# Will this change to a Trainium2 kernel pass its check?

The kernel runs 3 model parts in a row (gpt2xl, stablelm, starcoder3) on the 8 cores of one Trainium2 chip. It is written with Tile and Bass and kept as a source tree under src/, which a build step joins into one file. The check builds it, runs it in the instruction-level simulator with the race detector on, and compares the outputs with a reference. The source before the change passes.

## The change

~~~diff
--- a/src/gpt2xl/attention.py
+++ b/src/gpt2xl/attention.py
@@ -5,8 +5,7 @@
 from src.gpt2xl.config import DH, HEADS, HW
 BANK_KEYS = 512
 def head(core, h):
-    low, high = slice(0, DH), slice(DH, 2 * DH)
-    return ((core.sb("qk0")[low, :], core.sb("k0")[:]), (core.sb("qk0")[high, :], core.sb("k21")[high, :]), (core.sb("qk1")[low, :], core.sb("k21")[low, :]))[h]
+    return core.sb(f"q{h}"), core.sb("k01" if h < 2 else "k2")
 def scores(core, i, h, bank):
     nc, n = core.nc, (i + 1) * P
     q, k = head(core, h)
--- a/src/gpt2xl/head24.py
+++ b/src/gpt2xl/head24.py
@@ -2,7 +2,7 @@
 from src.common.cost import act, dve, product
 from src.common.softmax import weights
 from src.common.weave import On, Side, Take
-from src.gpt2xl.config import A, B, DH, KT, krows
+from src.gpt2xl.config import A, B, DH, KT
 BANK_KEYS = 512
 def project(core, c):
     nc, g, w, n = core.nc, core.vec["gh"], core.sb("w24"), c.own
@@ -14,8 +14,7 @@
     acc = core.ps(bank, [P, n])
     yield On("pe", KT * product(n))
     for k in range(KT):
-        r = krows(k)
-        nc.tensor.matmul(acc[:], lhsT=w[0:r, k, 0:P], rhs=own[0:r, k, :], start=k == 0, stop=k == KT - 1)
+        nc.tensor.matmul(acc[:], lhsT=w[:, k, 0:P], rhs=own[:, k, :], start=k == 0, stop=k == KT - 1)
     yield Side("dve", dve(n))
     nc.vector.tensor_scalar(qk[:], acc[:], g.col("qk24"), core.sb("qscale")[:, 1:2], ALU.add, ALU.mult)
     core.give(bank)
@@ -23,8 +22,7 @@
     acc = core.ps(bank, [n, DH])
     yield On("pe", KT * product(DH))
     for k in range(KT):
-        r = krows(k)
-        nc.tensor.matmul(acc[:], lhsT=own[0:r, k, :], rhs=w[0:r, k, P : P + DH], start=k == 0, stop=k == KT - 1)
+        nc.tensor.matmul(acc[:], lhsT=own[:, k, :], rhs=w[:, k, P : P + DH], start=k == 0, stop=k == KT - 1)
     yield On("dve", dve(DH))
     nc.vector.tensor_copy(out=v[:], in_=acc[:])
     core.give(bank)
@@ -60,7 +58,7 @@
     yield On("pe", len(blocks) * product(DH))
     for j, (x, r, _) in enumerate(blocks):
         nc.tensor.matmul(mix[:], lhsT=pt[0 : x.own, j, :], rhs=core.sb(f"v24_{x.name}")[:, r, :], start=j == 0, stop=j == len(blocks) - 1)
-    out, outT = core.sb(f"mix24_{c.name}", [n, DH]), core.sb(f"mix24T_{c.name}", [DH, n])
+    out, outT = core.sb(f"mix24_{c.name}", [n, DH]), core.sb(f"mix24T_{c.name}")
     yield On("dve", 150 + dve(DH))
     nc.vector.reciprocal(sm[:, 4:5], sm[:, 4:5])
     nc.vector.tensor_scalar(out[:], mix[:], sm[:, 4:5], None, ALU.mult)
@@ -70,6 +68,6 @@
     yield On("pe", product(P))
     nc.tensor.transpose(t[:], out[:], core.consts.ident[0:n, 0:n])
     yield On("dve", dve(n))
-    nc.vector.tensor_scalar(outT[:], t[:], g.col("v24", 0, DH), None, ALU.add)
+    nc.vector.tensor_scalar(outT[0:DH, :], t[:], g.col("v24", 0, DH), None, ALU.add)
     core.give(bank)
 
--- a/src/gpt2xl/loads.py
+++ b/src/gpt2xl/loads.py
@@ -23,7 +23,11 @@
     pool.memset(table[DH:P, 1::2], 1.0)
     pool.tensor_copy(out=core.sb("parity", [P, 1], F32)[:], in_=table[:, core.own("gpsimd", 1)])
 def clear(core):
-    core.nc.vector.memset(core.sb("wo", [P, KT, DP])[:, :, D:DP], 0.0)
+    wo = core.sb("wo", [P, KT, DP])
+    core.nc.vector.memset(wo[:, :, D:DP], 0.0)
+    core.nc.vector.memset(wo[DH:P, KT - 1, 0:D], 0.0)
+    for c in (A, B):
+        core.nc.vector.memset(core.sb(f"mix24T_{c.name}", [P, c.own])[DH:P, :], 0.0)
     for name in ("x_own", *(f"xn{i}" for i in range(4))):
         core.nc.gpsimd.memset(core.sb(name, [96 if name == "x_own" else P, DP])[:, D:DP], 0.0)
 def rows(core, tiles):
@@ -41,7 +45,7 @@
 def query_vectors(core):
     q, k = (given(core)[f"b_{n}"][core.own("scalar", HW)] for n in "qk")
     core.vec["gq"] = Vectors(core, "gq", [
-        ("qk0", 1, [(0, 0, q[0:P])]), ("qk1", 1, [(0, 0, q[P:HW]), (0, DH, k[0:DH])]), ("qk2", 1, [(0, 0, k[DH:HW])]),
+        ("qk0", 1, [(0, 0, q[0:P])]), ("qk1", 1, [(0, 0, k[0:P])]), ("qk2", 1, [(0, 0, q[P:HW]), (0, DH, k[P:HW])]),
     ], core.nc.scalar, core.nc.vector)
 def head_vectors(core):
     v = given(core)
@@ -56,12 +60,14 @@
     core.vec["g2"] = Vectors(core, "g2", [(n, FT if n == "b_up" else KT, split(v[n], P)) for n in ("g_m", "b_m", "b_up", "b_down")], core.nc.gpsimd)
 def queries_keys(core):
     nc, w = core.nc, core.sb("wqk", [P, KT, 2 * HW])
+    for t in (w, core.sb("wv", [P, KT, HW]), core.sb("w24", [P, KT, HW])):
+        nc.gpsimd.memset(t[LAST:P, KT - 1, :], 0.0)
     for i, n in enumerate("qk"):
         tiles_in(lambda out, in_: nc.sync.dma_start(out=out, in_=in_), w[:, :, i * HW : (i + 1) * HW], core.ins[f"{LAYER}w_{n}"][:, core.own("sync", HW)])
 def values(core):
-    tiles_in(lambda out, in_: core.nc.sync.dma_start(out=out, in_=in_), core.sb("wv", [P, KT, HW])[:], core.ins[LAYER + "w_v"][:, core.own("sync", HW)])
+    tiles_in(lambda out, in_: core.nc.sync.dma_start(out=out, in_=in_), core.sb("wv")[:], core.ins[LAYER + "w_v"][:, core.own("sync", HW)])
 def head24(core, n):
-    i, w24 = "qkv".index(n), core.sb("w24", [P, KT, HW])
+    i, w24 = "qkv".index(n), core.sb("w24")
     tiles_in(lambda out, in_: core.nc.sync.dma_start(out=out, in_=in_), w24[:, :, i * DH : (i + 1) * DH], core.ins[f"{LAYER}w_{n}"][:, HEADS * 8 * DH : D])
 def outputs(core):
     wo, src, quarter = core.sb("wo"), core.ins[LAYER + "w_o"], D // 4
@@ -75,9 +81,12 @@
     return core.stream.load(tile, [main, (tile[0:last, full, 0:cols], src[full * P : full * P + last, :])], urgent)
 def mlp(core):
     up = core.sb("wup", [P, KT, F])
+    core.nc.vector.memset(up[LAST:P, KT - 1, :], 0.0)
     return mlp_part(core, up, "w_up", KT - 1, F, LAST, True)
 def mlp_down(core):
     dn = core.sb("wdn", [P, FT, DP])
     core.nc.vector.memset(dn[:, :, D:DP], 0.0)
+    for rows in (slice(F % P, 2 * (F % P)), slice(2 * (F % P), P)):
+        core.nc.vector.memset(dn[rows, FT - 1, 0:D], 0.0)
     return mlp_part(core, dn, "w_down", FT - 1, D, F % P, False)
 
--- a/src/gpt2xl/mlp.py
+++ b/src/gpt2xl/mlp.py
@@ -3,7 +3,7 @@
 from src.common.gemm import gemm
 from src.common.norm import norm
 from src.common.weave import Either, Gap, On, Side, Wait
-from src.gpt2xl.config import A, B, EPS, FT, KT, LAST, frows, krows
+from src.gpt2xl.config import A, B, EPS, FLAST, FT, KT, LAST, frows
 from src.gpt2xl.qkv import tokens_of
 GELU_SET = "gelu_apprx_tanh_and_others"
 def norm2(core, c):
@@ -21,6 +21,9 @@
 def up(core, c, late):
     nc, g, h, w = core.nc, core.vec["g2"], tokens_of(core, "h2", c), core.sb("wup")
     hid = core.sb(f"hid_{c.name}", [P, FT, c.n])
+    yield On("dve", 400)
+    for rows in (slice(FLAST, 2 * FLAST), slice(2 * FLAST, P)):
+        nc.vector.memset(hid[rows, FT - 1, :], 0.0)
     def gelu(m, src):
         r = frows(m)
         core.use_table(GELU_SET)
@@ -33,7 +36,7 @@
             yield Side("act", act(c.n))
             gelu(m, ps)
         core.give(bank)
-    yield from gemm(core, c.banks, FT, KT, c.n, lambda m, k: w[0 : krows(k), k, m * P : m * P + frows(m)], lambda k: h[0 : krows(k), :, k, :], evacuate, frows)
+    yield from gemm(core, c.banks, FT, KT, c.n, lambda m, k: w[:, k, m * P : m * P + frows(m)], lambda k: h[:, :, k, :], evacuate, frows)
     if late:
         for i in B.tiles:
             yield Wait(f"soft{i}")
@@ -52,8 +55,8 @@
             core.copy(engine, to[:, :, m, :], ps.rearrange("p (s t) -> p s t", t=c.own))
             core.give(bank)
         def lhsT(m, k, first=first):
-            return w[0 : frows(k), k, (first + m) * P : (first + m + 1) * P]
-        yield from gemm(core, c.banks, last - first, FT, c.n, lhsT, lambda k: hid[0 : frows(k), k, :], evacuate)
+            return w[:, k, (first + m) * P : (first + m + 1) * P]
+        yield from gemm(core, c.banks, last - first, FT, c.n, lhsT, lambda k: hid[:, k, :], evacuate)
         core.weave.done[f"made{part}_{c.name}"] = core.weave.now
         yield Gap(dve(c.n))
         name = f"part{part}_{c.name}"
--- a/src/gpt2xl/oproj.py
+++ b/src/gpt2xl/oproj.py
@@ -1,13 +1,12 @@
 from src.common.core import ALU, BANK, F32, P
 from src.common.cost import dve, product
 from src.common.weave import On, Take
-from src.gpt2xl.config import DH, KT
+from src.gpt2xl.config import KT
 def passes(core, c):
     got = core.sb(f"got_{c.name}")[:].rearrange("p (r two) (j t) -> p r two j t", two=2, j=2)
     thirds = core.sb(f"thirds_{c.name}", [P, 4, c.own])
     core.nc.vector.tensor_tensor(thirds[:], got[:, :, 0, 1, :], got[:, :, 1, 1, :], ALU.add)
-    out = [(P, r, got[:, r // 2, r % 2, 0, :]) for r in range(8)] + [(P, 8 + r, thirds[:, r, :]) for r in range(4)]
-    return out + [(DH, 12, core.sb(f"mix24T_{c.name}")[:])]
+    return [*((r, got[:, r // 2, r % 2, 0, :]) for r in range(8)), *((8 + r, thirds[:, r, :]) for r in range(4)), (12, core.sb(f"mix24T_{c.name}")[:])]
 def project(core, c):
     nc, w, n = core.nc, core.sb("wo"), c.own
     x2, res = core.sb(f"x2_{c.name}", [P, KT, n], F32), core.sb("xres")
@@ -16,11 +15,11 @@
     for first in range(0, KT, each):
         bank = yield Take(c.banks)
         open_sums.append((range(first, min(KT, first + each)), bank, core.ps(bank, [P, each, n])))
-    for i, (rows, tile, mix) in enumerate(todo):
+    for i, (tile, mix) in enumerate(todo):
         for tiles, _, acc in open_sums:
             yield On("pe", len(tiles) * product(n))
             for m in tiles:
-                lhsT = w[0:rows, tile, m * P : (m + 1) * P]
+                lhsT = w[:, tile, m * P : (m + 1) * P]
                 nc.tensor.matmul(acc[:, m - tiles[0], :], lhsT=lhsT, rhs=mix, start=not i and m == tiles[0], stop=i == len(todo) - 1, skip_group_check=True)
     for tiles, bank, acc in open_sums:
         at = slice(tiles[0], tiles[-1] + 1)
--- a/src/gpt2xl/plan.py
+++ b/src/gpt2xl/plan.py
@@ -6,7 +6,7 @@
     "wo": (KT * DP * 2, "start", "o_b"), "wup": (KT * F * 2, "ld_mlp", "up_b"), "wdn": (FT * DP * 2, "ld_mlp", "down_b"),
     "x_own": (DP * 2, "start", "own"), "xres": (KT * 96 * 4, "own", "o_b"),
     "h1_a": (KT * A.n * 2, "ln1", "a_in"), "h1_b": (KT * B.n * 2, "ln1_b", "b_in"),
-    "qk0": (T * 2, "qkv_a", "attn_b"), "qk1": (T * 2, "qkv_a", "attn_b"), "qk2": (T * 2, "qkv_a", "attn_b"), "k0": (T * 2, "qkv_a", "attn_b"), "k21": (T * 2, "qkv_a", "attn_b"),
+    "q0": (T * 2, "start", "attn_b"), "q1": (T * 2, "start", "attn_b"), "q2": (T * 2, "start", "attn_b"), "k01": (T * 2, "qkv_a", "attn_b"), "k2": (T * 2, "qkv_a", "attn_b"),
     "v": (6 * HW * 2, "qkv_a", "attn_b"),
     "gap": ((7 * B.own + B.n) * 4, "start", "attn_a"), "parities": (32, "start", "attn_a"),
     "k24_a": (A.n * 2, "start", "mix24_b"), "v24_a": (8 * 64 * 2, "start", "mix24_b"), "k24_b": (B.n * 2, "start", "mix24_b"), "v24_b": (8 * 64 * 2, "start", "mix24_b"),
@@ -32,7 +32,7 @@
         f"h1own_{n}": (own, f"h24_{n}", f"h24_{n}"), f"qk24_{n}": (2 * c.own, f"h24_{n}", f"mix24_{n}"), f"v24o_{n}": (128, f"h24_{n}", f"mix24_{n}"),
         f"mask24_{n}": (2 * c.n, "start", f"mix24_{n}"), f"p24_{n}": (2 * (c.first + c.n), f"mix24_{n}", f"mix24_{n}"),
         f"pt24_{n}": (16 * c.own * 2, f"mix24_{n}", f"mix24_{n}"), f"sm24_{n}": (32, f"mix24_{n}", f"mix24_{n}"), f"mix24_{n}": (128, f"mix24_{n}", f"mix24_{n}"),
-        f"mix24T_{n}": (2 * c.own, f"mix24_{n}", f"o_{n}"), f"mixT_{n}": (2 * c.n * 2, f"attn_{n}", f"o_{n}"),
+        f"mix24T_{n}": (2 * c.own, "start", f"o_{n}"), f"mixT_{n}": (2 * c.n * 2, f"attn_{n}", f"o_{n}"),
         f"x2_{n}": (2 * own, f"o_{n}", f"down_{n}"), f"thirds_{n}": (4 * c.own * 2, f"o_{n}", f"o_{n}"), f"c_{n}": (2 * own, norm, norm), f"sq_{n}": (2 * own, norm, norm),
         f"st_{n}": (3 * c.own * 4, norm, norm), f"h2own_{n}": (own, norm, f"up_{n}"),
         f"hid_{n}": (FT * c.n * 2, f"up_{n}", f"down_{n}"), 
--- a/src/gpt2xl/qkv.py
+++ b/src/gpt2xl/qkv.py
@@ -1,46 +1,55 @@
 from src.common.core import ACT, ALU, F32, P
 from src.common.cost import act, copies, dve, product
-from src.common.gemm import gemm
+from src.common.gemm import BURST
 from src.common.weave import Either, On, Take
-from src.gpt2xl.config import DH, HW, KT, SCALE, T, krows
+from src.gpt2xl.config import DH, HW, KT, SCALE, T
 def tokens_of(core, name, c):
     return core.sb(f"{name}_{c.name}")[:].rearrange("p r (k t) -> p r k t", t=c.own)
+LOW, HIGH, ALL = slice(0, DH), slice(DH, P), slice(0, P)
 def first_scales(core):
     s = core.sb("qscale", [P, 6], F32)
-    core.nc.vector.memset(s[:, 0:2], SCALE)
-    core.nc.vector.memset(s[DH:P, 1:2], 1.0)
-    core.nc.vector.memset(s[:, 2:3], 1.0)
+    for rows, m, scale in ((ALL, 0, SCALE), (ALL, 1, 1.0), (LOW, 2, SCALE), (HIGH, 2, 1.0)):
+        core.nc.vector.memset(s[rows, m : m + 1], scale)
+    for h, zeros in enumerate((HIGH, LOW, HIGH)):
+        core.nc.vector.memset(core.sb(f"q{h}", [P, T])[zeros, :], 0.0)
 def scales(core):
     s = core.sb("qscale")
     yield On("dve", 200)
     core.nc.vector.tensor_tensor(s[:, 3:6], core.vec["gq"].cols[:, 0:3], s[:, 0:3], ALU.mult)
-def read(core, engine, m, out, ps):
+def read(core, engine, m, rows, out, ps):
     s = core.sb("qscale")
+    bias, scale = s[rows, 3 + m : 4 + m], s[rows, m : m + 1]
     if engine == "act":
-        core.nc.scalar.activation(out, ps, ACT.Identity, bias=s[:, 3 + m : 4 + m], scale=s[:, m : m + 1])
+        core.nc.scalar.activation(out, ps, ACT.Identity, bias=bias, scale=scale)
     else:
-        core.nc.vector.tensor_scalar(out, ps, s[:, m : m + 1], s[:, 3 + m : 4 + m], ALU.mult, ALU.add)
+        core.nc.vector.tensor_scalar(out, ps, scale, bias, ALU.mult, ALU.add)
 def queries_keys(core, c, tiles):
     nc, g, w, h, first, n = core.nc, core.vec["gq"], core.sb("wqk"), core.sb(f"h1_{c.name}"), tiles[0] * P, len(tiles) * P
-    dst = [core.sb(f"qk{m}", [P, T]) for m in range(3)]
-    at, own = slice(first, first + n), slice(first - c.first, first - c.first + n)
-    def evacuate(m, ps, bank):
+    k01, k2 = core.sb("k01", [P, T]), core.sb("k2", [P, T])
+    at, own, each = slice(first, first + n), slice(first - c.first, first - c.first + n), max(1, int(BURST / product(n)))
+    for m, parts in enumerate((((ALL, 0, P),), ((ALL, HW, P),), ((LOW, P, DH), (HIGH, HW + P, DH)))):
+        bank = yield Take(c.banks)
+        acc = core.ps(bank, [P, n])
+        for start in range(0, KT, each):
+            last = min(KT, start + each)
+            yield On("pe", (last - start) * product(n))
+            for k in range(start, last):
+                for rows, col, wide in parts:
+                    nc.tensor.matmul(acc[rows, :], lhsT=w[:, k, col : col + wide], rhs=h[:, k, own], start=k == 0, stop=k == KT - 1)
         if g.cols is None:
             yield from g.turn()
             yield from scales(core)
-        engine = yield Either({"dve": dve(n), "act": act(n) + 90}, side=m < 2)
-        read(core, engine, m, dst[m][:, at], ps)
+        for rows, out in (((LOW, core.sb("q0")), (HIGH, core.sb("q1"))), ((ALL, k01),), ((HIGH, k2), (LOW, core.sb("q2"))))[m]:
+            engine = yield Either({"dve": dve(n), "act": act(n) + 90}, side=m < 2)
+            read(core, engine, m, rows, out[rows, at], acc[rows, :])
         core.give(bank)
-    yield from gemm(core, c.banks, 3, KT, n, lambda m, k: w[0 : krows(k), k, m * P : (m + 1) * P], lambda k: h[0 : krows(k), k, own], evacuate)
-    k0, swapped = core.sb("k0", [DH, T]), core.sb("k21", [P, T])
-    for out, lhsT, rhs in ((k0, core.consts.ident[DH:P, DH:P], dst[1][DH:P, at]), (swapped, core.consts.swap[:], dst[2][:, at])):
-        bank = yield Take(c.banks)
-        ps = core.ps(bank, [P, n])[0 : out.shape[0], :]
-        yield On("pe", product(n))
-        nc.tensor.matmul(ps, lhsT=lhsT, rhs=rhs, start=True, stop=True)
-        engine = yield Either(copies(n, half=False))
-        core.copy(engine, out[:, at], ps)
-        core.give(bank)
+    bank = yield Take(c.banks)
+    ps = core.ps(bank, [P, n])[LOW, :]
+    yield On("pe", product(n) + 200)
+    nc.tensor.matmul(ps, lhsT=core.consts.ident[HIGH, HIGH], rhs=k2[HIGH, at], start=True, stop=True)
+    engine = yield Either(copies(n, half=False))
+    core.copy(engine, k2[LOW, at], ps)
+    core.give(bank)
 def values(core, c, tiles):
     nc, w, v, h = core.nc, core.sb("wv"), core.sb("v", [P, 6, HW]), core.sb(f"h1_{c.name}")
     for i in tiles:
@@ -48,8 +57,7 @@
         acc = core.ps(bank, [P, HW])
         yield On("pe", KT * product(HW))
         for k in range(KT):
-            r = krows(k)
-            nc.tensor.matmul(acc[:], lhsT=h[0:r, k, at : at + P], rhs=w[0:r, k, :], start=k == 0, stop=k == KT - 1)
+            nc.tensor.matmul(acc[:], lhsT=h[:, k, at : at + P], rhs=w[:, k, :], start=k == 0, stop=k == KT - 1)
         engine = yield Either(copies(HW, half=False))
         core.copy(engine, v[:, i, :], acc[:])
         core.give(bank)
--- a/src/stablelm/loads.py
+++ b/src/stablelm/loads.py
@@ -11,6 +11,7 @@
         yield from core.stream.load(w, [(w[:], core.ins[LAYER + key][:, :].rearrange("(k p) c -> p k c", p=P))])
 def down(core):
     w, src, full = core.sb("s_wd", [P, FT, D]), core.ins[LAYER + "w_down"], FT - 1
+    core.nc.gpsimd.memset(w[FLAST:P, full, :], 0.0)
     main = w[:, 0:full, :], src[0 : full * P, :].rearrange("(k p) c -> p k c", p=P)
     return core.stream.load(w, [main, (w[0:FLAST, full, :], src[full * P : F, :])])
 
--- a/src/stablelm/mlp.py
+++ b/src/stablelm/mlp.py
@@ -2,7 +2,7 @@
 from src.common.cost import act, dve, product
 from src.common.sections import Sections
 from src.common.weave import Gap, On, Side, Take
-from src.stablelm.config import FT, KT, OWN, OWNERS, PARTS, SUMS, TOKENS, frows
+from src.stablelm.config import FLAST, FT, KT, OWN, OWNERS, PARTS, SUMS, TOKENS, frows
 TANH_SETS = ("gelu_apprx_tanh_and_others", "exp_and_others")
 BLOCK = 4
 def gate_up(core):
@@ -10,6 +10,7 @@
     tmp = [core.sb(f"s_t{i}", [P, TOKENS], F32) for i in range(2)]
     if core.table not in TANH_SETS:
         core.use_table(TANH_SETS[0])
+    core.nc.gpsimd.memset(hid[FLAST:P, FT - 1, :], 0.0)
     sections = Sections(core, "gate_up", 4)
     for m in range(FT):
         banks = (yield Take("pairs")), (yield Take("pairs"))
@@ -68,7 +69,7 @@
         for i, acc in enumerate(banks):
             cols = slice((m + i) * P, (m + i + 1) * P)
             for k in range(FT):
-                mm = nc.tensor.matmul(acc[:], lhsT=w[0 : frows(k), k, cols], rhs=hid[0 : frows(k), k, :], start=k == 0, stop=k == FT - 1)
+                mm = nc.tensor.matmul(acc[:], lhsT=w[:, k, cols], rhs=hid[:, k, :], start=k == 0, stop=k == FT - 1)
             mm.then_inc(made, 1)
             engine, src = (nc.scalar if i % 2 else nc.vector), acc[:].rearrange("p (s t) -> p s t", t=OWN)
             engine.wait_ge(made, i + 1)
--- a/src/starcoder3/attention.py
+++ b/src/starcoder3/attention.py
@@ -40,13 +40,14 @@
     nc.vector.tensor_scalar(p, p, sm[:, 1:2], None, ALU.mult)
     yield from turn(core, p, pT)
     bank, v, vn = (yield Take("gemm")), core.sb("c_v"), core.sb("c_vn")
-    mix = core.ps(bank, [P, PAIRS, GROUP])
+    mix, rows = core.ps(bank, [P, PAIRS, GROUP]), [slice(i * GROUP, (i + 1) * GROUP) for i in range(PAIRS)]
     for i in range(PAIRS):
-        rows = slice(i * GROUP, (i + 1) * GROUP)
-        yield On("pe", (BLOCKS + 1) * product(GROUP))
+        yield On("pe", BLOCKS * product(GROUP))
         for b in range(BLOCKS):
-            nc.tensor.matmul(mix[:, i, :], lhsT=v[:, i, b * P : (b + 1) * P], rhs=pT[:, b, rows], start=b == 0, stop=False)
-        nc.tensor.matmul(mix[:, i, :], lhsT=vn[:, i, :], rhs=pT[0:1, BLOCKS, rows], start=False, stop=True)
+            nc.tensor.matmul(mix[:, i, :], lhsT=v[:, i, b * P : (b + 1) * P], rhs=pT[:, b, rows[i]], start=not i and not b, stop=False, skip_group_check=True)
+    yield On("pe", PAIRS * product(GROUP) + 200)
+    for i in range(PAIRS):
+        nc.tensor.matmul(mix[:, i, :], lhsT=vn[:, i, :], rhs=pT[0:1, BLOCKS, rows[i]], start=False, stop=i == PAIRS - 1, skip_group_check=True)
     out = core.sb("c_mix", [P, KV, GROUP, SEQS])
     yield On("dve", 400)
     for b in range(SEQS):
~~~

## Review

Nothing has been read yet; the diff alone shows that q0, q1, q2 and mix24T get the lifetime "start", and that contraction rows past the tensor end are now zeroed instead of sliced off. Which step names, sizes and lifetimes does src/gpt2xl/plan.py hold, and how does it place tiles?

~~~text
$ cat -n src/gpt2xl/plan.py | sed -n '1,75p'
1	from src.gpt2xl.config import A, B, DP, F, FT, HW, KT, T
2	BUFFERS = {
3	    "g1_rows": (256, "start", "ln1"), "g1": (4 * 26, "ln1", "ln1_b"), "gq_rows": (256, "start", "qkv_a"), "gq": (12, "qkv_a", "qkv_a"), "gh_rows": (256, "start", "h24_a"), "gh": (4 * 17, "h24_a", "b_in"),
4	    "g2_rows": (256, "start", "o_a"), "g2": (4 * 46, "o_a", "down_b"), "qscale": (24, "start", "qkv_b"), "parity": (4, "start", "attn_b"),
5	    "wqk": (KT * 2 * HW * 2, "start", "qkv_b"), "wv": (KT * HW * 2, "start", "qkv_b"), "w24": (KT * HW * 2, "start", "h24_b"),
6	    "wo": (KT * DP * 2, "start", "o_b"), "wup": (KT * F * 2, "ld_mlp", "up_b"), "wdn": (FT * DP * 2, "ld_mlp", "down_b"),
7	    "x_own": (DP * 2, "start", "own"), "xres": (KT * 96 * 4, "own", "o_b"),
8	    "h1_a": (KT * A.n * 2, "ln1", "a_in"), "h1_b": (KT * B.n * 2, "ln1_b", "b_in"),
9	    "qk0": (T * 2, "qkv_a", "attn_b"), "qk1": (T * 2, "qkv_a", "attn_b"), "qk2": (T * 2, "qkv_a", "attn_b"), "k0": (T * 2, "qkv_a", "attn_b"), "k21": (T * 2, "qkv_a", "attn_b"),
10	    "v": (6 * HW * 2, "qkv_a", "attn_b"),
11	    "gap": ((7 * B.own + B.n) * 4, "start", "attn_a"), "parities": (32, "start", "attn_a"),
12	    "k24_a": (A.n * 2, "start", "mix24_b"), "v24_a": (8 * 64 * 2, "start", "mix24_b"), "k24_b": (B.n * 2, "start", "mix24_b"), "v24_b": (8 * 64 * 2, "start", "mix24_b"),
13	    "got_a": (8 * 2 * A.own * 2, "start", "o_a"), "got_b": (8 * 2 * B.own * 2, "start", "o_b"),
14	    "h2_a": (KT * A.n * 2, "start", "up_a"), 
15	    "h2_b": (KT * B.n * 2, "link2", "up_b"), 
16	}
17	for i in range(6):
18	    norm = "ln1" if i < 2 else "ln1_b"
19	    BUFFERS |= {f"x{i}": (DP * 2, "start", norm)}
20	    if i < 4:
21	        BUFFERS |= {f"xn{i}": (DP * 2, "start", "both"), f"ln1_st{i}": (5 * 6 * 4, "start", "both")}
22	for i in range(3):
23	    BUFFERS |= {f"p{i}": (T * 2, "attn_a", "attn_b"), f"pt{i}": (8 * 128 * 2, "attn_a", "attn_b"), f"sm{i}": (32, "attn_a", "attn_b"), f"mix{i}": (2 * 128 * 2, "attn_a", "attn_b")}
24	for c in (A, B):
25	    for part, (first, last) in enumerate(c.parts):
26	        size = (last - first) * c.n * 2
27	        BUFFERS |= {f"part{part}_{c.name}": (size, f"down_{c.name}", f"down_{c.name}"), f"slots{part}_{c.name}": (size, "link2" if c is A else "link4", f"down_{c.name}")}
28	        BUFFERS[f"rows{part}_{c.name}"] = ((last - first) * 256, "rows_a" if c is A else "down_b", f"rows_{c.name}")
29	    n = c.name
30	    own, norm = KT * c.own * 2, "n_b" if c is B else "o_a"
31	    BUFFERS |= {
32	        f"h1own_{n}": (own, f"h24_{n}", f"h24_{n}"), f"qk24_{n}": (2 * c.own, f"h24_{n}", f"mix24_{n}"), f"v24o_{n}": (128, f"h24_{n}", f"mix24_{n}"),
33	        f"mask24_{n}": (2 * c.n, "start", f"mix24_{n}"), f"p24_{n}": (2 * (c.first + c.n), f"mix24_{n}", f"mix24_{n}"),
34	        f"pt24_{n}": (16 * c.own * 2, f"mix24_{n}", f"mix24_{n}"), f"sm24_{n}": (32, f"mix24_{n}", f"mix24_{n}"), f"mix24_{n}": (128, f"mix24_{n}", f"mix24_{n}"),
35	        f"mix24T_{n}": (2 * c.own, f"mix24_{n}", f"o_{n}"), f"mixT_{n}": (2 * c.n * 2, f"attn_{n}", f"o_{n}"),
36	        f"x2_{n}": (2 * own, f"o_{n}", f"down_{n}"), f"thirds_{n}": (4 * c.own * 2, f"o_{n}", f"o_{n}"), f"c_{n}": (2 * own, norm, norm), f"sq_{n}": (2 * own, norm, norm),
37	        f"st_{n}": (3 * c.own * 4, norm, norm), f"h2own_{n}": (own, norm, f"up_{n}"),
38	        f"hid_{n}": (FT * c.n * 2, f"up_{n}", f"down_{n}"), 
39	        f"y0T_{n}": (own, f"down_{n}", f"rows_{n}"),
40	    }
~~~

src/gpt2xl/plan.py gives sizes and lifetimes, but placement is elsewhere. Hazards to check: SBUF space for q0 to q2 from start; unwritten rows 64 to 127 of h1, h1own, got and hid; two accumulation groups in one bank in queries_keys; manual increments in stablelm, where a gpsimd memset of hid must precede PE reads. How does src/stablelm/mlp.py order hid between engines?

~~~text
$ cat -n src/stablelm/mlp.py | sed -n '1,80p'
1	from src.common.core import ACT, ALU, F32, P
2	from src.common.cost import act, dve, product
3	from src.common.sections import Sections
4	from src.common.weave import Gap, On, Side, Take
5	from src.stablelm.config import FT, KT, OWN, OWNERS, PARTS, SUMS, TOKENS, frows
6	TANH_SETS = ("gelu_apprx_tanh_and_others", "exp_and_others")
7	BLOCK = 4
8	def gate_up(core):
9	    h, hid = [core.sb(f"s_h{i}") for i in range(2)], core.sb("s_hid", [P, FT, TOKENS])
10	    tmp = [core.sb(f"s_t{i}", [P, TOKENS], F32) for i in range(2)]
11	    if core.table not in TANH_SETS:
12	        core.use_table(TANH_SETS[0])
13	    sections = Sections(core, "gate_up", 4)
14	    for m in range(FT):
15	        banks = (yield Take("pairs")), (yield Take("pairs"))
16	        yield On("pe", 2 * KT * product(TOKENS))
17	        pair(core, sections, m, h, hid, tmp[m % 2], *(core.ps(b, [P, TOKENS]) for b in banks))
18	        yield Side("act", act(TOKENS))
19	        yield Side("dve", 2 * dve(TOKENS))
20	        for b in banks:
21	            core.give(b)
22	    yield Gap(2 * dve(TOKENS))
23	def pair(core, sections, m, h, hid, t, gate, up):
24	    nc, r, done = core.nc, frows(m), {}
25	    section, (gated, upped, curved, ended) = sections.open(done)
26	    x, cols = [t[:].rearrange("p r (k t) -> p r k t", t=OWN) for t in h], slice(m * P, m * P + r)
27	    wg, wu = core.sb("s_wg"), core.sb("s_wu")
28	    with section:
29	        runs = [(w, out, made, part) for part in range(2) for w, out, made in ((wg, gate, gated), (wu, up, upped))]
30	        for w, out, made, part in runs if m == 0 else sorted(runs, key=lambda run: run[1] is up):
31	            for k in range(*PARTS[part]):
32	                mm = nc.tensor.matmul(out[0:r, :], lhsT=w[:, k, cols], rhs=x[part][:, 0:OWNERS, k - PARTS[part][0], :], start=k == 0, stop=k == KT - 1)
33	            if part:
34	                mm.then_inc(made, 1)
35	        nc.scalar.wait_ge(gated, 1)
36	        nc.scalar.activation(t[0:r, :], gate[0:r, :], ACT.Tanh, scale=0.5).then_inc(curved, 1)
37	        nc.vector.wait_ge(curved, 1)
38	        nc.vector.scalar_tensor_tensor(t[0:r, :], t[0:r, :], 1.0, gate[0:r, :], ALU.add, ALU.mult).then_inc(curved, 1)
39	        nc.vector.wait_ge(upped, 1)
40	        nc.vector.wait_ge(curved, 2)
41	        nc.vector.scalar_tensor_tensor(hid[0:r, m, :], t[0:r, :], 0.5, up[0:r, :], ALU.mult, ALU.mult).then_inc(ended, 1)
42	        done.update({(gated, 1): [], (upped, 1): [wg[:], wu[:], h[0][:], h[1][:]], (curved, 2): [], (ended, 1): [gate[:], up[:], t[:], hid[:]]})
43	def down(core):
44	    nc, sections = core.nc, Sections(core, "s_down", 2)
45	    for part, (first, last) in enumerate(SUMS):
46	        y = core.sb(f"s_y{part}", [P, 8, (last - first) * OWN])
47	        nc.gpsimd.memset(y[:, OWNERS:8, :], 0.0)
48	        for m in range(first, last, BLOCK):
49	            banks = []
50	            for _ in range(BLOCK):
51	                banks.append((yield Take("pairs")))
52	            yield On("pe", BLOCK * FT * product(TOKENS))
53	            block(core, sections, m, m - first, [core.ps(b, [P, TOKENS]) for b in banks], y)
54	            yield Side("act", BLOCK / 2 * act(TOKENS))
55	            yield Side("dve", BLOCK / 2 * dve(TOKENS))
56	            for b in banks:
57	                core.give(b)
58	        yield Gap(dve(TOKENS))
59	        send = core.link.scatter(core.sb(f"s_slots{part}")[:], y[:])
60	        if last < KT:
61	            core.weave.spawn("send_s", core.weave.within(core.weave.current, send), before="main")
62	        else:
63	            yield from send
64	def block(core, sections, m, at, banks, y):
65	    nc, w, hid, done = core.nc, core.sb("s_wd"), core.sb("s_hid"), {}
66	    to, (section, (made, read)) = y[:].rearrange("p s (k t) -> p s k t", t=OWN), sections.open(done)
67	    with section:
68	        for i, acc in enumerate(banks):
69	            cols = slice((m + i) * P, (m + i + 1) * P)
70	            for k in range(FT):
71	                mm = nc.tensor.matmul(acc[:], lhsT=w[0 : frows(k), k, cols], rhs=hid[0 : frows(k), k, :], start=k == 0, stop=k == FT - 1)
72	            mm.then_inc(made, 1)
73	            engine, src = (nc.scalar if i % 2 else nc.vector), acc[:].rearrange("p (s t) -> p s t", t=OWN)
74	            engine.wait_ge(made, i + 1)
75	            out = to[:, 0:OWNERS, at + i, :]
76	            (nc.scalar.copy(out, src) if i % 2 else nc.vector.tensor_copy(out=out, in_=src)).then_inc(read, 1)
77	        done.update({(made, BLOCK): [w[:], hid[:]], (read, BLOCK): [*(acc[:] for acc in banks), y[:]]})
~~~

src/stablelm/mlp.py lines 25 to 42 write hid inside a section whose done map names hid[:] at ended, while lines 68 to 77 read hid in another section that names it at made; the ordering with the new gpsimd memsets of hid and w is not shown there. How does src/common/sections.py wait for earlier accesses and publish later ones?

~~~text
$ cat -n src/common/sections.py | sed -n '1,60p'
1	class Sections:
2	    def __init__(self, core, name, count, sets=2):
3	        self.core, self.name, self.turn = core, name, 0
4	        self.sets = [[core.tc.alloc_semaphore(f"{name}{s}_{i}") for i in range(count)] for s in range(sets)]
5	    def open(self, done):
6	        self.turn += 1
7	        return self.core.tc.tile_critical(name=f"{self.name}{self.turn}", done=done), self.sets[self.turn % len(self.sets)]
~~~

The order of the gpsimd memset of s_hid and s_wd against the sections and the stream load is still open, and so is every placement in SBUF. Which lines of src/ define the stream loader, the planner, the tile and bank makers and the gemm burst?

~~~text
$ grep -rnE '^class |def (load|sb|ps|give|gemm|product|krows|frows|place|own|tiles_in|tiles)\b|BURST|FLAST =|^LAST =|LAST,|KT, |BUFFERS|krows|mix24T|"k0"|"k21"|qk[012]"' src
src/starcoder3/norm.py:5:from src.starcoder3.config import EPS, KT, OWN, ROWS
src/starcoder3/norm.py:8:    x, hx = core.sb("c_x", [P, KT, OWN], F32), core.sb("c_hx", [P, 8, 2, ROWS * OWN])
src/starcoder3/norm.py:11:    nc.vector.tensor_copy(out=x[:, 16:KT, :], in_=y[:, 0 : KT - 16, 1::2])
src/starcoder3/norm.py:12:    work = [core.sb(n, [P, KT, OWN], F32)[:] for n in ("c_c", "c_sq")]
src/starcoder3/norm.py:17:    yield from norm(core, x[:], *work, core.sb("c_st", [P, 3, OWN], F32), KT, P, OWN, EPS, g.wide("g_a", KT, 0, OWN), g.wide("b_a", KT, 0, OWN), to(0), shares)
src/starcoder3/plan.py:1:from src.starcoder3.config import BLOCKS, CACHE, KT, OWN, PAIRS, ROWS, SEQS, TILES
src/starcoder3/plan.py:4:BUFFERS = {
src/starcoder3/loads.py:3:from src.starcoder3.config import BLOCKS, D, HEADS, KT, KV, PAIRS, ROWS, TILES
src/starcoder3/loads.py:10:        ("g_a", KT, split(v["g_a"], P)), ("b_a", KT, split(v["b_a"], P)), ("qkv", TILES, qkv), ("b_o", ROWS, split(v["b_o"], P)),
src/starcoder3/loads.py:22:    w = core.sb("c_wo", [P, KT, ROWS * P])
src/schedule.py:3:from src.common.consts import BUFFERS as CONST_BUFFERS
src/schedule.py:8:from src.common.warm import BUFFERS as WARM_BUFFERS
src/schedule.py:13:from src.gpt2xl.plan import BUFFERS as GPT2XL_BUFFERS
src/schedule.py:18:from src.stablelm.plan import BUFFERS as STABLELM_BUFFERS
src/schedule.py:25:from src.starcoder3.plan import BUFFERS as STARCODER3_BUFFERS
src/schedule.py:172:        core.arena, core.psum = Arena(sb, STEPS, {**CONST_BUFFERS, **WARM_BUFFERS, **GPT2XL_BUFFERS, **STABLELM_BUFFERS, **STARCODER3_BUFFERS}), ps
src/common/warm.py:4:BUFFERS = {"zeros": (2 * COLUMNS, "start", "end")}
src/common/warm.py:5:class Warm:
src/common/arena.py:7:def place(wanted, free, order):
src/common/arena.py:18:class Arena:
src/common/sections.py:1:class Sections:
src/common/core.py:11:class Core:
src/common/core.py:16:    def sb(self, name, shape=None, dtype=BF16):
src/common/core.py:23:    def ps(self, slot, shape, dtype=F32):
src/common/core.py:26:    def give(self, slot):
src/common/core.py:34:    def own(self, engine, n, base=0):
src/common/gemm.py:4:BURST = 280
src/common/gemm.py:5:def gemm(core, group, m_tiles, k_tiles, n, lhsT, rhs, evacuate, rows=lambda m: P):
src/common/gemm.py:6:    each = max(1, int(BURST / product(n)))
src/common/stream.py:15:class Stream:
src/common/stream.py:19:    def load(self, tile, parts, urgent=False):
src/common/weave.py:5:class On:
src/common/weave.py:12:class Either:
src/common/weave.py:16:class Gap:
src/common/weave.py:19:class Wait:
src/common/weave.py:22:class Take:
src/common/weave.py:24:class Thread:
src/common/weave.py:28:class Weave:
src/common/weave.py:59:    def give(self, slot):
src/common/cost.py:3:def product(n):
(120 lines in all)
~~~

Sections pass their done map to tile_critical (src/common/sections.py lines 5 to 7), so those lines did not show how the hid memset is ordered. The grep located Arena at src/common/arena.py line 18 and its construction at src/schedule.py line 172, but was cut at 40 lines. How does Arena place tiles, and what shapes and lifetimes does it enforce?

~~~text
$ cat -n src/common/arena.py | sed -n '1,70p'
1	from src.common.core import BF16
2	LIMIT = 207 * 1024
3	ALIGN = 32
4	TURNS = 60
5	def size_of(dtype):
6	    return 2 if dtype == BF16 else 4
7	def place(wanted, free, order):
8	    offset, placed = {}, []
9	    for name, (size, born, dies) in sorted(wanted.items(), key=lambda kv: (order(*kv[1]), kv[0])):
10	        at = 0
11	        for lo, hi in sorted((o, o + s) for o, s, b, d in placed if not (free(d, born) or free(dies, b))):
12	            if at + size <= lo:
13	                break
14	            at = max(at, hi)
15	        offset[name] = at
16	        placed.append((at, size, born, dies))
17	    return offset, max(o + s for o, s, _, _ in placed)
18	class Arena:
19	    def __init__(self, pool, steps, buffers):
20	        self.pool, self.buffers = pool, buffers
21	        past = {}
22	        def look(step):
23	            if step not in past:
24	                past[step] = set(steps[step]).union(*(look(p) for p in steps[step]))
25	            return past[step]
26	        for step in steps:
27	            look(step)
28	        self.free = free = lambda dies, born: dies in past[born]
29	        count = {s: len(p) for s, p in past.items()}
30	        self.wanted = wanted = {n: (-(-size // ALIGN) * ALIGN, born, dies) for n, (size, born, dies) in buffers.items()}
31	        for turn in range(TURNS):
32	            order = lambda size, born, dies: -size * (1 + turn % 5 / 8 * (count[dies] - count[born]) + (size * (turn + 7) // 32) % 11 * turn / 99)
33	            self.offset, self.top = place(wanted, free, order)
34	            if self.top <= LIMIT:
35	                break
36	        assert self.top <= LIMIT, f"SBUF: {self.top} bytes wanted, {LIMIT} there"
37	    def before(self, step):
38	        born = [(self.offset[n], self.wanted[n][0]) for n, b in self.buffers.items() if b[1] == step]
39	        needs = set()
40	        for n, (size, _, dies) in self.wanted.items():
41	            at = self.offset[n]
42	            if self.free(dies, step) and any(at < o + s and o < at + size for o, s in born):
43	                needs.add(dies)
44	        return needs
45	    def tile(self, name, shape, dtype):
46	        size = size_of(dtype)
47	        for n in shape[1:]:
48	            size *= n
49	        assert size <= self.buffers[name][0], f"{name} needs {size} bytes, the plan has {self.buffers[name][0]}"
50	        return self.pool.tile(list(shape), dtype, name=name, offset=self.offset[name])
~~~

src/common/arena.py lines 31 to 36 try up to 60 orderings against 207 * 1024 bytes, and line 49 checks each size against the plan; the fit itself remains open. The next hazards are order of allocation and rows 64 to 127 of received tiles. In which order do the schedule's steps run the loads, clears, first_scales and the gpt2xl phases?

~~~text
$ cat -n src/schedule.py | sed -n '32,111p'
32	STEPS = {
33	    "start": (), "ld_wo": ("start",), "ld_vec": ("attn_a",), "ln1": ("start",), "ln1_b": ("start",), "both": ("ln1", "ln1_b"), "ld_mlp": ("both",), "qkv_a": ("ln1",), "own": ("qkv_a",), "h24_a": ("qkv_a",), "mix24_a": ("h24_a",), "attn_a": ("qkv_a",),
34	    "a_in": ("qkv_a", "h24_a"), "qkv_b": ("ln1_b", "qkv_a"), "h24_b": ("ln1_b", "mix24_a"), "mix24_b": ("h24_b",), "attn_b": ("ln1_b", "attn_a"), "b_in": ("attn_b", "mix24_b", "qkv_b"),
35	    "ld_sgu": ("qkv_b", "h24_b", "a_in"), "o_a": ("attn_a", "mix24_a", "own", "ld_wo"), "link2": ("attn_b", "h24_b", "o_a", "qkv_b"), "h2_a": ("o_a",), "up_a": ("h2_a", "ld_mlp", "qkv_b"), "down_a": ("up_a", "link2"),
36	    "o_b": ("b_in", "o_a"), "n_b": ("o_b", "link2"), "link3": ("down_a",), "rows_a": ("s_in",), "up_b": ("n_b",), "down_b": ("up_b", "link4"),
37	    "rows_b": ("down_b",), "s_in": ("link3", "ld_vec"), "s_up": ("s_in", "ld_sgu"), "ld_sdn": ("o_b",), "ld_ck": ("o_b",), "s_down": ("s_up", "ld_sdn", "link3b"),
38	    "link3b": ("rows_a", "n_b"), "link4": ("s_down",), "s_out": ("link4",), "rows_s": ("c_qkv",), "ld_cqkv": ("s_up", "o_b"), "ld_cv": ("s_up", "o_b"), "ld_co": ("s_down",),
39	    "c_in": ("s_out",), "c_keys": ("ld_ck", "s_up"), "c_qkv": ("c_in", "ld_cqkv"), "c_attn": ("c_qkv", "c_keys", "ld_cv"), "end": ("c_attn", "ld_co"),
40	}
41	def start(core):
42	    core.warm, core.consts, core.stream = Warm(core), Consts(core, EPSILONS), Stream(core)
43	    core.use_table(ROOT_SET)
44	    core.warm.start(WARM_UP)
45	    loads.rows(core, range(4))
46	    loads.first_vectors(core)
47	    qkv.first_scales(core)
48	    loads.query_vectors(core)
49	    loads.clear(core)
50	    loads.queries_keys(core)
51	    core.consts.rest()
52	    loads.values(core)
53	    for n, tiles in (("q", (4,)), ("k", (5,)), ("v", ())):
54	        loads.rows(core, tiles)
55	        loads.head24(core, n)
56	    loads.own_rows(core)
57	    loads.head_vectors(core)
58	    loads.masks(core)
59	    loads.parity(core)
60	    loads.mlp_vectors(core)
61	    links.first(core)
62	def in_turn(*stages):
63	    for stage in stages:
64	        yield from stage
65	def wait(step):
66	    yield Wait(step)
67	def at_once(trace):
68	    return lambda core: trace(core) and None
69	def stepper(core):
70	    return lambda name, *stages: core.weave.step(name, *((lambda s=s: s(core)) for s in stages))
71	def main_line(core):
72	    w, step = core.weave, stepper(core)
73	    a = lambda stage, *args: lambda core: stage(core, A, *args)
74	    yield from step("ln1", a(norm1.norm1, ()))
75	    yield from step("qkv_a", a(qkv.queries_keys, A.tiles), a(qkv.values, A.tiles))
76	    w.spawn("shared_a", shared_head(core, A, "own", norm1.residual), before="main")
77	    yield from step("attn_a", a(attention.attention, "main"), a(attention.send))
78	    yield Wait("mix24_a")
79	    yield Wait("own")
80	    yield Wait("ld_wo")
81	    w.done["a_in"] = w.now
82	    w.spawn("o_a", step("o_a", a(oproj.project), a(mlp.norm2)), before="all")
83	    yield Wait("o_a")
84	    yield from step("h2_a", a(mlp.send, True))
85	    yield Wait("ld_mlp")
86	    for i in B.tiles:
87	        yield Wait(f"soft{i}")
88	    yield from step("up_a", a(mlp.up, False))
89	    yield Wait("link2")
90	    yield from step("down_a", a(mlp.down, lambda part: output.finish(core, A, part)))
91	    yield Wait("sent_h2_b")
92	    yield from step("link3", links.third)
93	    yield from step("s_in", s_norm.norm_in)
94	    w.spawn("rows_a", step("rows_a", *(a(output.rows_out, i, False) for i in range(len(A.parts)))), before="main")
95	    yield Wait("ld_sgu")
96	    yield from step("s_up", s_mlp.gate_up)
97	    yield Wait("ld_sdn")
98	    yield Wait("rows_a")
99	    yield from step("link3b", links.between)
100	    yield from step("s_down", s_mlp.down)
101	    yield from step("link4", links.fourth)
102	    yield from step("s_out", s_output.finish)
103	    yield from step("c_in", c_qkv.rope, c_norm.norm_in)
104	    yield Wait("ld_cqkv")
105	    yield from step("c_qkv", c_qkv.project)
106	    yield Wait("c_keys")
107	    yield Wait("ld_cv")
108	    w.spawn("rows_s", step("rows_s", s_output.rows_out), before="b")
109	    yield from step("c_attn", c_qkv.turn, c_qkv.new_values, c_attention.attend)
110	    yield Wait("ld_co")
111	    yield from step("end", c_output.project)
~~~

src/schedule.py lines 45 to 61 put rows, first_scales, clear, queries_keys, values and head24 in that order, so wo, w24 and wv are allocated before their later plain uses. A further hazard: the change makes column 1 of qscale all 1.0, while head24 project still multiplies by qscale[:, 1:2]. How does src/gpt2xl/head24.py use that product, and what rows of own exist?

~~~text
$ cat -n src/gpt2xl/head24.py | sed -n '1,75p'
1	from src.common.core import ALU, BF16, F32, P
2	from src.common.cost import act, dve, product
3	from src.common.softmax import weights
4	from src.common.weave import On, Side, Take
5	from src.gpt2xl.config import A, B, DH, KT, krows
6	BANK_KEYS = 512
7	def project(core, c):
8	    nc, g, w, n = core.nc, core.vec["gh"], core.sb("w24"), c.own
9	    yield from g.turn()
10	    own = core.sb(f"h1own_{c.name}", [P, KT, n])
11	    yield On("act", act(KT * n))
12	    nc.scalar.copy(own[:], core.sb(f"h1_{c.name}")[:, :, core.own("scalar", n)])
13	    qk, v, bank = core.sb(f"qk24_{c.name}", [P, n]), core.sb(f"v24o_{c.name}", [n, DH]), (yield Take("turn"))
14	    acc = core.ps(bank, [P, n])
15	    yield On("pe", KT * product(n))
16	    for k in range(KT):
17	        r = krows(k)
18	        nc.tensor.matmul(acc[:], lhsT=w[0:r, k, 0:P], rhs=own[0:r, k, :], start=k == 0, stop=k == KT - 1)
19	    yield Side("dve", dve(n))
20	    nc.vector.tensor_scalar(qk[:], acc[:], g.col("qk24"), core.sb("qscale")[:, 1:2], ALU.add, ALU.mult)
21	    core.give(bank)
22	    bank = yield Take("turn")
23	    acc = core.ps(bank, [n, DH])
24	    yield On("pe", KT * product(DH))
25	    for k in range(KT):
26	        r = krows(k)
27	        nc.tensor.matmul(acc[:], lhsT=own[0:r, k, :], rhs=w[0:r, k, P : P + DH], start=k == 0, stop=k == KT - 1)
28	    yield On("dve", dve(DH))
29	    nc.vector.tensor_copy(out=v[:], in_=acc[:])
30	    core.give(bank)
31	    yield from core.link.gather(core.sb(f"k24_{c.name}")[:], qk[DH:P, :], more=True)
32	    yield from core.link.gather(core.sb(f"v24_{c.name}")[:], v[:])
33	def attend(core, c):
34	    nc, g, n, m = core.nc, core.vec["gh"], c.own, core.sb(f"mask24_{c.name}")
35	    chunks, q, keys = [x for x in (A, B) if x.first <= c.first], core.sb(f"qk24_{c.name}"), c.first + c.n
36	    bank = yield Take("score2")
37	    s = core.ps(bank, [n, 2 * BANK_KEYS])
38	    yield On("pe", 2 * product(keys))
39	    for x in chunks:
40	        at = slice(x.banks_at, x.banks_at + x.n)
41	        nc.tensor.matmul(s[:, at], lhsT=q[0:DH, :], rhs=core.sb(f"k24_{x.name}")[:].rearrange("p r t -> p (r t)"), start=True, stop=x is not c)
42	        if x is c:
43	            nc.tensor.matmul(s[:, at], lhsT=core.consts.ident[0:n, 0:n], rhs=m[:], start=False, stop=True)
44	    first = c.banks_at if c is A else B.banks_at
45	    p, pt, sm = core.sb(f"p24_{c.name}", [n, keys]), core.sb(f"pt24_{c.name}", [P, 16, n]), core.sb(f"sm24_{c.name}", [n, 8], F32)
46	    yield from weights(core, s[:, first : first + keys], keys, p[:], sm[:, 0:1], sm[:, 4:5])
47	    core.give(bank)
48	    blocks = [(x, r, x.banks_at - first + r * x.own) for x in chunks for r in range(8)]
49	    bank = yield Take("turn")
50	    t = core.ps(bank, [P, 16, n], BF16)
51	    yield On("pe", len(blocks) * product(n))
52	    for j, (x, r, col) in enumerate(blocks):
53	        nc.tensor.transpose(t[0 : x.own, j, :], p[:, col : col + x.own], core.consts.ident[0:n, 0:n])
54	    for i, x in enumerate(chunks):
55	        yield On("dve", dve(8 * n))
56	        nc.vector.tensor_copy(out=pt[0 : x.own, i * 8 : i * 8 + 8, :], in_=t[0 : x.own, i * 8 : i * 8 + 8, :])
57	    core.give(bank)
58	    bank = yield Take("turn")
59	    mix = core.ps(bank, [n, DH])
60	    yield On("pe", len(blocks) * product(DH))
61	    for j, (x, r, _) in enumerate(blocks):
62	        nc.tensor.matmul(mix[:], lhsT=pt[0 : x.own, j, :], rhs=core.sb(f"v24_{x.name}")[:, r, :], start=j == 0, stop=j == len(blocks) - 1)
63	    out, outT = core.sb(f"mix24_{c.name}", [n, DH]), core.sb(f"mix24T_{c.name}", [DH, n])
64	    yield On("dve", 150 + dve(DH))
65	    nc.vector.reciprocal(sm[:, 4:5], sm[:, 4:5])
66	    nc.vector.tensor_scalar(out[:], mix[:], sm[:, 4:5], None, ALU.mult)
67	    core.give(bank)
68	    bank = yield Take("turn")
69	    t = core.ps(bank, [DH, n], BF16)
70	    yield On("pe", product(P))
71	    nc.tensor.transpose(t[:], out[:], core.consts.ident[0:n, 0:n])
72	    yield On("dve", dve(n))
73	    nc.vector.tensor_scalar(outT[:], t[:], g.col("v24", 0, DH), None, ALU.add)
74	    core.give(bank)
~~~

No check of the change has run yet, so tolerance and SBUF margin were not shown. The scale hazard in head24 needs its users and the scale in softmax. Which lines of src/ read qscale, SCALE, mix24T, the weights function and its scale argument, or the tiles qk0 to k21, and where is LAST and FLAST set?

~~~text
$ grep -rnE 'qscale|SCALE\b.*=|= .*SCALE|\bACT\.Exp|def weights|scale=|FLAST =|LAST =|def (krows|frows)|sb\("(q[012]|k01|k2|qk[012]|k0|k21)"|mix24T|"hid|KT.*LAST' src
src/starcoder3/config.py:11:SCALE = 0.088388348
src/common/norm.py:9:    nc.scalar.activation(out, var, ACT.Ln, bias=core.consts.eps(eps)[0:rows, :], scale=scale)
src/common/norm.py:10:    nc.scalar.activation(out, out, ACT.Exp, scale=-0.5)
src/common/norm.py:31:    nc.scalar.activation(sq, c, ACT.Square, scale=1.0)
src/common/softmax.py:5:def weights(core, scores, n, p, negmax, total):
src/common/softmax.py:11:    nc.scalar.activation(p, scores, ACT.Exp, bias=negmax, scale=1.0, accum_out=total)
src/gpt2xl/norm1.py:21:    nc.scalar.activation(work, x, ACT.Identity, scale=1.0, accum_out=total)
src/gpt2xl/norm1.py:24:    nc.scalar.activation(work, x, ACT.Square, bias=less, scale=1.0, accum_out=square)
src/gpt2xl/norm1.py:51:                nc.scalar.activation(h[:, k, at], ps[:, k - first, :], ACT.Identity, bias=g.col("b_a", k), scale=g.col("g_a", k))
src/gpt2xl/config.py:1:T, D, KT, LAST = 768, 1600, 13, 64
src/gpt2xl/config.py:5:F, FT, FLAST = 800, 7, 32
src/gpt2xl/config.py:7:SCALE = 0.125
src/gpt2xl/config.py:18:def frows(m):
src/gpt2xl/config.py:20:def krows(k):
src/gpt2xl/mlp.py:6:from src.gpt2xl.config import A, B, EPS, FT, KT, LAST, frows, krows
src/gpt2xl/mlp.py:15:    yield from norm(core, x2[:], *work, st, KT, LAST, c.own, EPS, g.wide("g_m", KT, 0, c.own), g.wide("b_m", KT, 0, c.own), own[:])
src/gpt2xl/mlp.py:23:    hid = core.sb(f"hid_{c.name}", [P, FT, c.n])
src/gpt2xl/mlp.py:27:        nc.scalar.activation(hid[0:r, m, :], src, ACT.Gelu_apprx_tanh, bias=g.col("b_up", m, r), scale=1.0)
src/gpt2xl/mlp.py:46:    w, hid = core.sb("wdn"), core.sb(f"hid_{c.name}")
src/gpt2xl/head24.py:20:    nc.vector.tensor_scalar(qk[:], acc[:], g.col("qk24"), core.sb("qscale")[:, 1:2], ALU.add, ALU.mult)
src/gpt2xl/head24.py:63:    out, outT = core.sb(f"mix24_{c.name}", [n, DH]), core.sb(f"mix24T_{c.name}", [DH, n])
src/gpt2xl/plan.py:4:    "g2_rows": (256, "start", "o_a"), "g2": (4 * 46, "o_a", "down_b"), "qscale": (24, "start", "qkv_b"), "parity": (4, "start", "attn_b"),
src/gpt2xl/plan.py:35:        f"mix24T_{n}": (2 * c.own, f"mix24_{n}", f"o_{n}"), f"mixT_{n}": (2 * c.n * 2, f"attn_{n}", f"o_{n}"),
src/gpt2xl/plan.py:38:        f"hid_{n}": (FT * c.n * 2, f"up_{n}", f"down_{n}"), 
src/gpt2xl/attention.py:9:    return ((core.sb("qk0")[low, :], core.sb("k0")[:]), (core.sb("qk0")[high, :], core.sb("k21")[high, :]), (core.sb("qk1")[low, :], core.sb("k21")[low, :]))[h]
src/gpt2xl/loads.py:5:from src.gpt2xl.config import A, B, D, DH, DP, F, FT, HEADS, HW, KT, LAST, T
src/gpt2xl/loads.py:7:def tiles_in(start, dst, src, full=KT - 1, last=LAST):
src/gpt2xl/loads.py:78:    return mlp_part(core, up, "w_up", KT - 1, F, LAST, True)
src/gpt2xl/qkv.py:9:    s = core.sb("qscale", [P, 6], F32)
src/gpt2xl/qkv.py:14:    s = core.sb("qscale")
src/gpt2xl/qkv.py:18:    s = core.sb("qscale")
src/gpt2xl/qkv.py:20:        core.nc.scalar.activation(out, ps, ACT.Identity, bias=s[:, 3 + m : 4 + m], scale=s[:, m : m + 1])
src/gpt2xl/qkv.py:35:    k0, swapped = core.sb("k0", [DH, T]), core.sb("k21", [P, T])
src/gpt2xl/oproj.py:10:    return out + [(DH, 12, core.sb(f"mix24T_{c.name}")[:])]
src/stablelm/config.py:2:F, FT, FLAST = 704, 6, 64
src/stablelm/config.py:7:def frows(m):
src/stablelm/mlp.py:36:        nc.scalar.activation(t[0:r, :], gate[0:r, :], ACT.Tanh, scale=0.5).then_inc(curved, 1)
~~~

src/common/softmax.py line 11 exponentiates with scale 1.0, so no other factor repairs head 24; src/stablelm/config.py line 2 sets FLAST 64. The next hazard is two interleaved accumulations, rows 0 to 63 and 64 to 127 of one bank, without skip_group_check. How do the libraries treat start, zeroing and groups per partition?

~~~text
$ grep -rnE 'skip_group_check|zero_region|pending_zero|accumulation group|pending group|has_written' lib/concourse
(library or docs, not printed)
~~~

The grep pointed to lib/concourse/kernels/einsum.py lines 600 and 718, where comments speak of clearing bits per bank and of one group per bank and row block, and to line 739, which passes skip_group_check=True. The matter is not settled by single lines. Do lines 700 to 745 start several row blocks of one bank, as the changed queries_keys does?

~~~text
$ cat -n lib/concourse/kernels/einsum.py | sed -n '696,750p'
(library or docs, not printed)
~~~

Lines 711 to 741 of lib/concourse/kernels/einsum.py interleave row blocks of one bank, each with its own start and stop, like the changed queries_keys, though with skip_group_check set; a refusal without it is not excluded. For h2, src/gpt2xl/mlp.py line 15 passes LAST to norm. Does src/common/norm.py write rows 64 to 127 of the last output tile?

~~~text
$ cat -n src/common/norm.py | sed -n '1,55p'
1	from src.common.core import ACT, ALU, AXIS, P
2	from src.common.cost import act, dve
3	from src.common.weave import On, Side, Take
4	ROOT_SET = "natural_log_exp_and_others"
5	def rstd(core, out, var, scale, eps):
6	    nc = core.nc
7	    rows = var.shape[0]
8	    core.use_table(ROOT_SET)
9	    nc.scalar.activation(out, var, ACT.Ln, bias=core.consts.eps(eps)[0:rows, :], scale=scale)
10	    nc.scalar.activation(out, out, ACT.Exp, scale=-0.5)
11	def sum_tiles(core, x, work):
12	    core.nc.vector.tensor_reduce(work, x.rearrange("p k t -> p t k"), AXIS.X, ALU.add)
13	def sum_partitions(core, bank, n, work):
14	    out = core.ps(bank, [P, n])
15	    core.nc.tensor.matmul(out[:], lhsT=core.consts.ones[:], rhs=work, start=True, stop=True)
16	    return out
17	def norm(core, x, c, sq, st, kt, last, n, eps, gain, bias, out, shape=lambda ap: ap):
18	    nc, width, once = core.nc, (kt - 1) * P + last, dve(kt * n)
19	    wide = lambda ap: ap.unsqueeze(1).to_broadcast([P, kt, n])
20	    yield On("dve", once)
21	    sum_tiles(core, x, st[:, 0, :])
22	    bank = yield Take("turn")
23	    yield On("pe", 500)
24	    total = sum_partitions(core, bank, n, st[:, 0, :])
25	    yield On("dve", once)
26	    nc.vector.scalar_tensor_tensor(c, wide(total[:]), -1.0 / width, x, ALU.mult, ALU.add)
27	    if last < P:
28	        nc.vector.memset(c[last:P, kt - 1, :], 0.0)
29	    core.give(bank)
30	    yield On("act", act(kt * n))
31	    nc.scalar.activation(sq, c, ACT.Square, scale=1.0)
32	    yield On("dve", once)
33	    sum_tiles(core, sq, st[:, 1, :])
34	    yield Side("dve", once)
35	    nc.vector.tensor_tensor(c, c, gain, ALU.mult)
36	    bank = yield Take("turn")
37	    yield On("pe", 500)
38	    total = sum_partitions(core, bank, n, st[:, 1, :])
39	    yield On("act", 2 * act(n))
40	    rstd(core, st[:, 2, :], total[:], 1.0 / width, eps)
41	    core.give(bank)
42	    yield On("dve", once)
43	    nc.vector.tensor_tensor(c, c, wide(st[:, 2, :]), ALU.mult)
44	    yield On("dve", once)
45	    nc.vector.tensor_tensor(out, shape(c), shape(bias), ALU.add)
~~~

src/common/norm.py line 28 zeroes c rows last to P in the last tile and line 45 writes every row of out, which src/gpt2xl/mlp.py line 15 gives as own[:]; how h2 is filled was not read. The order of the new memsets of wup, wdn and s_wd against the loads remains; the diff puts them just before core.stream.load. How does src/common/stream.py guard the tile against earlier writes?

~~~text
$ cat -n src/common/stream.py | sed -n '1,60p'
1	from concourse import mybir
2	from src.common.weave import On
3	DEPTH, RINGS = 8, 2
4	ROW, PIECE = 512, 1 << 19
5	BYTES_PER_NS = 250
6	AFTER = mybir.DependencyInfo(mybir.DependencyClass.Sync, mybir.DependencyReason.DATA)
7	def pieces(out):
8	    rows, cols = 2 * out.shape[0], out.shape[-1]
9	    width = -(-cols // -(-cols // ROW))
10	    deep = max(1, PIECE // (rows * width)) if len(out.shape) == 3 else 1
11	    for k in range(0, out.shape[1] if len(out.shape) == 3 else 1, deep):
12	        for first in range(0, cols, width):
13	            at = slice(first, min(cols, first + width))
14	            yield (slice(None), slice(k, min(out.shape[1], k + deep)), at) if len(out.shape) == 3 else (slice(None), at)
15	class Stream:
16	    def __init__(self, core):
17	        self.core, self.sections = core, 0
18	        self.rings = [[core.tc.alloc_semaphore(f"stream{r}_{i}") for i in range(DEPTH)] for r in range(RINGS)]
19	    def load(self, tile, parts, urgent=False):
20	        core, sync, sent, done = self.core, self.core.nc.sync, {}, {}
21	        yield On("dma", 0.0)
22	        ring, self.sections = self.rings[self.sections % RINGS], self.sections + 1
23	        with core.tc.tile_critical(name=f"stream{self.sections}", done=done) as section:
24	            todo = [(out[at], in_[at]) for out, in_ in parts for at in pieces(out)]
25	            for turn, (out, in_) in enumerate(todo):
26	                i = turn % DEPTH
27	                if i in sent:
28	                    sync.wait_ge(ring[i], 16 * sent[i])
29	                sync.dma_start(out=out, in_=in_).then_inc(ring[i], 16)
30	                sent[i] = sent.get(i, 0) + 1
31	            done.update({(ring[i], 16 * n): [tile[:]] for i, n in sent.items()})
32	        if core.exchanged is not None and not urgent:
33	            core.tc.add_manual_dep(section, core.exchanged.ins.name, AFTER, reason="loads leave the DMA engines to the exchanges")
34	        for out, _ in todo:
35	            yield On("dma", out.nbytes() / BYTES_PER_NS)
~~~

src/common/stream.py lines 23 to 31 put the loads in a tile_critical whose done map names tile[:], so a memset of the same tile before it is likely ordered, though its lowering was not read. SBUF fit, the group check without skip_group_check and the starcoder3 change stay open. Does the check report wrong values, from head 24 queries that lost their 0.125?

## Verdict

1. The change reorders query and key columns, zero-fills partial contraction tiles and renumbers qscale. 2. Before, qscale column 1 was SCALE in rows 0 to 63 and 1.0 in rows 64 to 127. Now column 1 is 1.0 in every row, and the mixed column is column 2. 3. src/gpt2xl/head24.py line 20, unchanged, still multiplies by qscale[:, 1:2]. Rows 0 to 63 are the queries of line 41, so they lose SCALE = 0.125 (src/gpt2xl/config.py line 7), and head 24 scores become 8 times too large. src/common/softmax.py line 11 uses scale 1.0, so nothing repairs this: it fires, unless the tolerance, not seen, hides one head. 4. Padding: src/gpt2xl/norm1.py line 51 writes h[:, k, at] in all rows, src/gpt2xl/head24.py line 12 copies all rows, and src/common/norm.py line 45 writes every row of the out that src/gpt2xl/mlp.py line 15 passes; no bad read shows there. 5. Loads: src/common/stream.py lines 23 to 31 name the tile in done; the memset order is likely kept, but tile_critical was not read. The same holds for s_hid in src/stablelm/mlp.py. 6. SBUF: src/common/arena.py lines 31 to 36 try up to 60 orders; the fit is open. 7. The two row-block groups of one bank resemble lib/concourse/kernels/einsum.py lines 711 to 741, which skip the group check; a refusal is open. The starcoder3 reordering is open too. Item 3 weighs most.

Forecast: wrong values.

## The check

~~~text
tile_stack_gpt2xl_stablelm_starcoder3.py: 41 modules, 1741 lines
Relative error of output 0 in the simulator: 2.630e-01
Relative error of output 1 in the simulator: 2.317e-01
Relative error of output 2 in the simulator: 1.715e-01
E   AssertionError: relative error 2.629947e-01 > 2e-2 in output 0
E   assert 0.26299471811998376 < 0.02
1 failed
~~~

## Finding the cause

The run ended in wrong values: relative error 2.629947e-01 in output 0 against 2e-2, and errors in outputs 1 and 2 as well. Head 24 is a proven fault; whether it explains all three outputs is open. Do the loads in src/gpt2xl/loads.py place weights, biases and zeros as the changed readers assume?

~~~text
$ cat -n src/gpt2xl/loads.py | sed -n '1,80p'
1	import concourse.bass as bass
2	from src.common.consts import MASKED
3	from src.common.core import ALU, F32, P
4	from src.common.vectors import Vectors, split
5	from src.gpt2xl.config import A, B, D, DH, DP, F, FT, HEADS, HW, KT, LAST, T
6	LAYER = "gpt2xl_"
7	def tiles_in(start, dst, src, full=KT - 1, last=LAST):
8	    if full:
9	        start(dst[:, 0:full, :], src[0 : full * P, :].rearrange("(k p) c -> p k c", p=P))
10	    if last:
11	        start(dst[0:last, full, :], src[full * P : full * P + last, :])
12	def masks(core):
13	    pool, most = core.nc.gpsimd, B.own * 7
14	    gap = core.sb("gap", [B.own, most + B.n], F32)
15	    pool.iota(gap[:], [[1, most + B.n]], base=-most, channel_multiplier=-1, allow_small_or_imprecise_dtypes=True)
16	    for c in (A, B):
17	        start = core.number("gpsimd") * -c.own + most
18	        pool.tensor_scalar(core.sb(f"mask24_{c.name}", [c.own, c.n])[:], gap[0 : c.own, bass.ds(start, c.n)], 0.0, MASKED, ALU.is_gt, ALU.mult)
19	def parity(core):
20	    pool, table = core.nc.gpsimd, core.sb("parities", [P, 8], F32)
21	    pool.memset(table[:], 0.0)
22	    pool.memset(table[0:DH, 0::2], 1.0)
23	    pool.memset(table[DH:P, 1::2], 1.0)
24	    pool.tensor_copy(out=core.sb("parity", [P, 1], F32)[:], in_=table[:, core.own("gpsimd", 1)])
25	def clear(core):
26	    wo = core.sb("wo", [P, KT, DP])
27	    core.nc.vector.memset(wo[:, :, D:DP], 0.0)
28	    core.nc.vector.memset(wo[DH:P, KT - 1, 0:D], 0.0)
29	    for c in (A, B):
30	        core.nc.vector.memset(core.sb(f"mix24T_{c.name}", [P, c.own])[DH:P, :], 0.0)
31	    for name in ("x_own", *(f"xn{i}" for i in range(4))):
32	        core.nc.gpsimd.memset(core.sb(name, [96 if name == "x_own" else P, DP])[:, D:DP], 0.0)
33	def rows(core, tiles):
34	    for i in tiles:
35	        core.nc.sync.dma_start(out=core.sb(f"x{i}", [P, DP])[:, 0:D], in_=core.ins[LAYER + "x"][i * P : (i + 1) * P, :])
36	def own_rows(core):
37	    x = core.sb("x_own")
38	    for c in (B, A):
39	        core.nc.sync.dma_start(out=x[c.at : c.at + c.own, 0:D], in_=core.ins[LAYER + "x"][core.own("sync", c.own, c.first), :])
40	def given(core):
41	    return {k[len(LAYER):]: a for k, a in core.ins.items() if k.startswith(LAYER)}
42	def first_vectors(core):
43	    v = given(core)
44	    core.vec["g1"] = Vectors(core, "g1", [(n, KT, split(v[n], P)) for n in ("g_a", "b_a")], core.nc.gpsimd, core.nc.vector)
45	def query_vectors(core):
46	    q, k = (given(core)[f"b_{n}"][core.own("scalar", HW)] for n in "qk")
47	    core.vec["gq"] = Vectors(core, "gq", [
48	        ("qk0", 1, [(0, 0, q[0:P])]), ("qk1", 1, [(0, 0, k[0:P])]), ("qk2", 1, [(0, 0, q[P:HW]), (0, DH, k[P:HW])]),
49	    ], core.nc.scalar, core.nc.vector)
50	def head_vectors(core):
51	    v = given(core)
52	    val = v["b_v"][core.own("gpsimd", HW)]
53	    shared = {n: v[f"b_{n}"][HEADS * 8 * DH : D] for n in "qkv"}
54	    core.vec["gh"] = Vectors(core, "gh", [
55	        ("qk24", 1, [(0, 0, shared["q"]), (0, DH, shared["k"])]),
56	        ("v", 2, split(val, P) + [(1, DH, val[P:HW])]), ("v24", 1, [(0, 0, shared["v"])]), ("b_o", KT, split(v["b_o"], P)),
57	    ], core.nc.gpsimd, core.nc.vector)
58	def mlp_vectors(core):
59	    v = given(core)
60	    core.vec["g2"] = Vectors(core, "g2", [(n, FT if n == "b_up" else KT, split(v[n], P)) for n in ("g_m", "b_m", "b_up", "b_down")], core.nc.gpsimd)
61	def queries_keys(core):
62	    nc, w = core.nc, core.sb("wqk", [P, KT, 2 * HW])
63	    for t in (w, core.sb("wv", [P, KT, HW]), core.sb("w24", [P, KT, HW])):
64	        nc.gpsimd.memset(t[LAST:P, KT - 1, :], 0.0)
65	    for i, n in enumerate("qk"):
66	        tiles_in(lambda out, in_: nc.sync.dma_start(out=out, in_=in_), w[:, :, i * HW : (i + 1) * HW], core.ins[f"{LAYER}w_{n}"][:, core.own("sync", HW)])
67	def values(core):
68	    tiles_in(lambda out, in_: core.nc.sync.dma_start(out=out, in_=in_), core.sb("wv")[:], core.ins[LAYER + "w_v"][:, core.own("sync", HW)])
69	def head24(core, n):
70	    i, w24 = "qkv".index(n), core.sb("w24")
71	    tiles_in(lambda out, in_: core.nc.sync.dma_start(out=out, in_=in_), w24[:, :, i * DH : (i + 1) * DH], core.ins[f"{LAYER}w_{n}"][:, HEADS * 8 * DH : D])
72	def outputs(core):
73	    wo, src, quarter = core.sb("wo"), core.ins[LAYER + "w_o"], D // 4
74	    heads = src[0 : 8 * HW, :].rearrange("(r x) c -> x r c", x=HW)
75	    columns = [slice(first, first + quarter) for first in range(0, D, quarter)]
76	    thirds = [(wo[odd * DH : (odd + 1) * DH, 8:12, at], heads[P:HW, odd::2, at]) for at in columns for odd in range(2)]
77	    return core.stream.load(wo, [(wo[:, 0:8, 0:D], heads[0:P, :, :]), *thirds, (wo[0:DH, 12, 0:D], src[8 * HW : D, :])], urgent=True)
78	def mlp_part(core, tile, key, full, cols, last, urgent):
79	    src = core.ins[LAYER + key]
80	    main = tile[:, 0:full, 0:cols], src[0 : full * P, :].rearrange("(k p) c -> p k c", p=P)
~~~

src/gpt2xl/loads.py lines 45 to 49 and 66 keep query, key and bias columns in matching order, and lines 28 and 64 zero only rows that the loads leave free. The attention readers of q0 to q2, k01 and k2 were not read. Does src/gpt2xl/attention.py pair each head with the right rows?

~~~text
$ cat -n src/gpt2xl/attention.py | sed -n '1,60p'
1	from src.common.core import ALU, BF16, F32, P
2	from src.common.cost import act, dve, product
3	from src.common.softmax import turn_weights, weights
4	from src.common.weave import On, Take, Wait
5	from src.gpt2xl.config import DH, HEADS, HW
6	BANK_KEYS = 512
7	def head(core, h):
8	    return core.sb(f"q{h}"), core.sb("k01" if h < 2 else "k2")
9	def scores(core, i, h, bank):
10	    nc, n = core.nc, (i + 1) * P
11	    q, k = head(core, h)
12	    s = core.ps(bank, [P, BANK_KEYS * len(bank)])
13	    for first in range(0, n, BANK_KEYS):
14	        last = min(n, first + BANK_KEYS)
15	        diagonal = last == n
16	        nc.tensor.matmul(s[:, first:last], lhsT=q[:, i * P : n], rhs=k[:, first:last], start=True, stop=not diagonal)
17	        if diagonal:
18	            nc.tensor.matmul(s[:, n - P : n], lhsT=core.consts.ident[:], rhs=core.consts.causal[:], start=False, stop=True)
19	    return s[:, 0:n]
20	class Tile:
21	    def __init__(self, core, c, i):
22	        self.core, self.c, self.i, self.n, self.left, self.soft = core, c, i, (i + 1) * P, HEADS, 0
23	        self.sm, self.bank, self.asked = core.sb(f"sm{i % 3}", [P, 8], F32), None, False
24	    def unit(self, h):
25	        core, n, sm = self.core, self.n, self.sm
26	        (turn,) = yield Take("unit")
27	        p, pt = core.sb(f"p{turn[1]}", [P, 768]), core.sb(f"pt{turn[1]}", [P, 8, P])
28	        bank = yield Take("score" if n <= BANK_KEYS else "score2")
29	        yield On("pe", product(n) + product(P))
30	        s = scores(core, self.i, h, bank)
31	        yield from weights(core, s, n, p[:, 0:n], sm[:, h : h + 1], sm[:, 4 + h : 5 + h])
32	        core.give(bank)
33	        self.soft += 1
34	        if self.soft == HEADS:
35	            core.weave.done[f"soft{self.i}"] = core.weave.now
36	        yield from turn_weights(core, "turn", p, P, self.i + 1, P, pt)
37	        if not self.asked:
38	            self.asked = True
39	            self.bank = yield Take("mix")
40	            self.mix = core.ps(self.bank, [P, HW])
41	            core.weave.done[f"mix{self.i}"] = core.weave.now
42	        yield Wait(f"mix{self.i}")
43	        yield On("pe", (self.i + 1) * product(DH))
44	        at, v = slice(h * DH, (h + 1) * DH), core.sb("v")
45	        for j in range(self.i + 1):
46	            core.nc.tensor.matmul(self.mix[:, at], lhsT=pt[:, j, :], rhs=v[:, j, at], start=j == 0, stop=j == self.i)
47	        core.give((turn,))
48	        self.left -= 1
49	        if not self.left:
50	            yield from self.close()
51	    def close(self):
52	        core, c, i, sm = self.core, self.c, self.i, self.sm
53	        nc, g, per = core.nc, core.vec["gh"], P // c.own
54	        out, mixT = core.sb(f"mix{i % 2}", [P, 2 * P]), core.sb(f"mixT_{c.name}", [P, 8, 2, c.own])
55	        yield On("dve", dve(HW) + 150)
56	        nc.vector.reciprocal(sm[:, 4 : 4 + HEADS], sm[:, 4 : 4 + HEADS])
57	        mix, share = self.mix[:].rearrange("p (h e) -> p h e", e=DH), sm[:, 4 : 4 + HEADS].unsqueeze(2).to_broadcast([P, HEADS, DH])
58	        nc.vector.tensor_tensor(out[:, 0:HW].rearrange("p (h e) -> p h e", e=DH), mix, share, ALU.mult)
59	        core.give(self.bank)
60	        yield On("act", act(HW - P))
~~~

src/gpt2xl/attention.py lines 8 and 16 contract all rows, and q0 and q1 carry zeros in the rows of the other head, and q2 in rows 64 to 127, where k2 holds the keys of head 2 a second time, so the pairing agrees with the reads in the diff. What remains is the applied queries_keys. Do scales, columns and rows of src/gpt2xl/qkv.py agree in the file as it now stands?

~~~text
$ cat -n src/gpt2xl/qkv.py | sed -n '7,64p'
7	    return core.sb(f"{name}_{c.name}")[:].rearrange("p r (k t) -> p r k t", t=c.own)
8	LOW, HIGH, ALL = slice(0, DH), slice(DH, P), slice(0, P)
9	def first_scales(core):
10	    s = core.sb("qscale", [P, 6], F32)
11	    for rows, m, scale in ((ALL, 0, SCALE), (ALL, 1, 1.0), (LOW, 2, SCALE), (HIGH, 2, 1.0)):
12	        core.nc.vector.memset(s[rows, m : m + 1], scale)
13	    for h, zeros in enumerate((HIGH, LOW, HIGH)):
14	        core.nc.vector.memset(core.sb(f"q{h}", [P, T])[zeros, :], 0.0)
15	def scales(core):
16	    s = core.sb("qscale")
17	    yield On("dve", 200)
18	    core.nc.vector.tensor_tensor(s[:, 3:6], core.vec["gq"].cols[:, 0:3], s[:, 0:3], ALU.mult)
19	def read(core, engine, m, rows, out, ps):
20	    s = core.sb("qscale")
21	    bias, scale = s[rows, 3 + m : 4 + m], s[rows, m : m + 1]
22	    if engine == "act":
23	        core.nc.scalar.activation(out, ps, ACT.Identity, bias=bias, scale=scale)
24	    else:
25	        core.nc.vector.tensor_scalar(out, ps, scale, bias, ALU.mult, ALU.add)
26	def queries_keys(core, c, tiles):
27	    nc, g, w, h, first, n = core.nc, core.vec["gq"], core.sb("wqk"), core.sb(f"h1_{c.name}"), tiles[0] * P, len(tiles) * P
28	    k01, k2 = core.sb("k01", [P, T]), core.sb("k2", [P, T])
29	    at, own, each = slice(first, first + n), slice(first - c.first, first - c.first + n), max(1, int(BURST / product(n)))
30	    for m, parts in enumerate((((ALL, 0, P),), ((ALL, HW, P),), ((LOW, P, DH), (HIGH, HW + P, DH)))):
31	        bank = yield Take(c.banks)
32	        acc = core.ps(bank, [P, n])
33	        for start in range(0, KT, each):
34	            last = min(KT, start + each)
35	            yield On("pe", (last - start) * product(n))
36	            for k in range(start, last):
37	                for rows, col, wide in parts:
38	                    nc.tensor.matmul(acc[rows, :], lhsT=w[:, k, col : col + wide], rhs=h[:, k, own], start=k == 0, stop=k == KT - 1)
39	        if g.cols is None:
40	            yield from g.turn()
41	            yield from scales(core)
42	        for rows, out in (((LOW, core.sb("q0")), (HIGH, core.sb("q1"))), ((ALL, k01),), ((HIGH, k2), (LOW, core.sb("q2"))))[m]:
43	            engine = yield Either({"dve": dve(n), "act": act(n) + 90}, side=m < 2)
44	            read(core, engine, m, rows, out[rows, at], acc[rows, :])
45	        core.give(bank)
46	    bank = yield Take(c.banks)
47	    ps = core.ps(bank, [P, n])[LOW, :]
48	    yield On("pe", product(n) + 200)
49	    nc.tensor.matmul(ps, lhsT=core.consts.ident[HIGH, HIGH], rhs=k2[HIGH, at], start=True, stop=True)
50	    engine = yield Either(copies(n, half=False))
51	    core.copy(engine, k2[LOW, at], ps)
52	    core.give(bank)
53	def values(core, c, tiles):
54	    nc, w, v, h = core.nc, core.sb("wv"), core.sb("v", [P, 6, HW]), core.sb(f"h1_{c.name}")
55	    for i in tiles:
56	        at, bank = i * P - c.first, (yield Take(c.banks))
57	        acc = core.ps(bank, [P, HW])
58	        yield On("pe", KT * product(HW))
59	        for k in range(KT):
60	            nc.tensor.matmul(acc[:], lhsT=h[:, k, at : at + P], rhs=w[:, k, :], start=k == 0, stop=k == KT - 1)
61	        engine = yield Either(copies(HW, half=False))
62	        core.copy(engine, v[:, i, :], acc[:])
63	        core.give(bank)
64	    core.weave.done[f"values{tiles[-1]}"] = core.weave.now
~~~

The pairing in attention is settled, while the size of the error in all three outputs is not. If one network feeds the next, one head can disturb all three. Which lines of src/ name qscale and the final outputs?

~~~text
$ grep -rnE 'qscale|outs\[|stablelm_x|starcoder3_x|_out"|core\.outs|def norm_in' src
src/starcoder3/norm.py:6:def norm_in(core):
src/starcoder3/output.py:27:    out = core.sb("c_out")
src/starcoder3/output.py:29:    nc.sync.dma_start(out=core.outs[2][:, :].rearrange("t (r c) -> t r c", c=ROWS * P), in_=out[:])
src/starcoder3/plan.py:12:    "c_mix": (72 * 2, "c_attn", "end"), "c_mixall": (8 * 72 * 2, "link4", "end"), "c_out": (8 * 384 * 2, "link4", "end"),
src/schedule.py:38:    "link3b": ("rows_a", "n_b"), "link4": ("s_down",), "s_out": ("link4",), "rows_s": ("c_qkv",), "ld_cqkv": ("s_up", "o_b"), "ld_cv": ("s_up", "o_b"), "ld_co": ("s_down",),
src/schedule.py:39:    "c_in": ("s_out",), "c_keys": ("ld_ck", "s_up"), "c_qkv": ("c_in", "ld_cqkv"), "c_attn": ("c_qkv", "c_keys", "ld_cv"), "end": ("c_attn", "ld_co"),
src/schedule.py:102:    yield from step("s_out", s_output.finish)
src/schedule.py:128:    w.spawn("b_out", to_mlp_b(core), before="main")
src/links.py:30:        *slots(core, B), core.sb("c_got", [P, 8, 96])[:], core.sb("c_slots", [P, 8, 84])[:], core.sb("c_mixall", [P, 8, 72])[:], core.sb("c_out", [24, 8, 384])[:],
src/gpt2xl/output.py:29:    core.nc.sync.dma_start(out=core.outs[0][c.first : c.first + c.n, part_of(c, part)[2]], in_=core.dram[f"y0{part}_{c.name}"][:, :])
src/gpt2xl/head24.py:19:    nc.vector.tensor_scalar(qk[:], acc[:], g.col("qk24"), core.sb("qscale")[:, 1:2], ALU.add, ALU.mult)
src/gpt2xl/plan.py:4:    "g2_rows": (256, "start", "o_a"), "g2": (4 * 46, "o_a", "down_b"), "qscale": (24, "start", "qkv_b"), "parity": (4, "start", "attn_b"),
src/gpt2xl/qkv.py:10:    s = core.sb("qscale", [P, 6], F32)
src/gpt2xl/qkv.py:16:    s = core.sb("qscale")
src/gpt2xl/qkv.py:20:    s = core.sb("qscale")
src/stablelm/norm.py:22:def norm_in(core):
src/stablelm/output.py:22:    nc.sync.dma_start(out=core.outs[1][:, :], in_=out[0:TOKENS, :])
src/stablelm/plan.py:7:    "s_x": (WIDE * 4, "s_in", "s_out"), "s_c": (WIDE * 4, "s_in", "s_in"), "s_sq": (WIDE * 4, "s_in", "s_in"), "s_st": (3 * OWN * 4, "s_in", "s_in"),
src/stablelm/plan.py:8:    "s_own": (WIDE * 2, "s_in", "s_up"), "s_h0": (4 * WIDE * 2, "down_a", "s_up"), "s_h1": (4 * WIDE * 2, "down_a", "s_up"), "s_slots0": (WIDES[0], "link3b", "s_out"), "s_slots1": (WIDES[1], "link3b", "s_out"),
src/stablelm/plan.py:10:    "s_y0": (WIDES[0], "s_down", "s_out"), "s_y1": (WIDES[1], "s_down", "s_out"), 
src/stablelm/plan.py:11:    "s_y1T": (WIDE * 2, "s_out", "rows_s"), "s_rows": (2 * KT * 128, "rows_s", "rows_s"),
~~~

src/gpt2xl/qkv.py lines 11, 30 and 42 agree in columns, rows and scales, and the grep lists src/gpt2xl/head24.py line 19 as the reader of qscale outside qkv.py, with column 1; it did not show how stablelm takes its input. Does moving that reader to column 2 bring the error under 2e-2?

The message names relative error 2.629947e-01 above 2e-2 in output 0. first_scales in src/gpt2xl/qkv.py used to keep SCALE in rows 0 to 63 and 1.0 in rows 64 to 127 of qscale column 1; the change moved that mixed pair to column 2 and set column 1 to 1.0 in all rows, for the keys of heads 0 and 1. src/gpt2xl/head24.py line 19 still multiplies the joint query and key rows of head 24 by qscale[:, 1:2]. Its queries therefore miss SCALE = 0.125, its scores are 8 times too large, and src/common/softmax.py line 11 exponentiates them with scale 1.0, so the weights of head 24 are wrong. The error likely spreads into outputs 1 and 2 because the later networks follow on the first.

~~~diff
--- a/src/gpt2xl/head24.py
+++ b/src/gpt2xl/head24.py
@@ -16,7 +16,7 @@
     for k in range(KT):
         nc.tensor.matmul(acc[:], lhsT=w[:, k, 0:P], rhs=own[:, k, :], start=k == 0, stop=k == KT - 1)
     yield Side("dve", dve(n))
-    nc.vector.tensor_scalar(qk[:], acc[:], g.col("qk24"), core.sb("qscale")[:, 1:2], ALU.add, ALU.mult)
+    nc.vector.tensor_scalar(qk[:], acc[:], g.col("qk24"), core.sb("qscale")[:, 2:3], ALU.add, ALU.mult)
     core.give(bank)
     bank = yield Take("turn")
     acc = core.ps(bank, [n, DH])
~~~

The check likely passes: head 24 queries get 0.125 and its keys 1.0 again, as before the change. The instructions and their order stay the same, so no new wait or race is expected, and all three relative errors should fall below 2e-2.

~~~text
tile_stack_gpt2xl_stablelm_starcoder3.py: 41 modules, 1741 lines
Relative error of output 0 in the simulator: 3.917e-03
Relative error of output 1 in the simulator: 5.489e-03
Relative error of output 2 in the simulator: 6.168e-03
1 passed
~~~

## Why

first_scales in src/gpt2xl/qkv.py fills columns 0 to 2 of the tile qscale. The change sets column 1, before 0.125 in rows 0 to 63 and 1.0 in rows 64 to 127, to 1.0 throughout and puts that pair in column 2. project in src/gpt2xl/head24.py still multiplied by column 1, so the queries of head 24 missed 0.125. The check ended at relative error 2.630e-01 in output 0. With that slice alone changed to 2:3, the error there was 3.917e-03 and the check passed. The runs do not isolate how the error reached outputs 1 and 2.

Before the change and in the version that passed, head 24 read a qscale column with 0.125 over its query rows and 1.0 over its key rows; the version that failed read 1.0 over both.

Read before the verdict: src/gpt2xl/plan.py:1-75, src/stablelm/mlp.py:1-80, src/common/sections.py:1-60, src/common/arena.py:1-70, src/schedule.py:32-111, src/gpt2xl/head24.py:1-75, lib/concourse/kernels/einsum.py:696-750, src/common/norm.py:1-55, src/common/stream.py:1-60.
